# Will this change to a Trainium2 kernel pass its check?

The kernel runs 3 model parts in a row (tinyllama, hgrn, minicpm2) on the 8 cores of one Trainium2 chip. It is written with Tile and Bass and kept as a source tree under src/, which a build step joins into one file. The check builds it, runs it in the instruction-level simulator with the race detector on, and compares the outputs with a reference. The source before the change passes.

## The change

~~~diff
--- a/src/common/stream.py
+++ b/src/common/stream.py
@@ -1,6 +1,6 @@
 from concourse import mybir
 from src.common.ctx import BF16
-RING = 3
+RING = 6
 class Load:
     def __init__(self, name, first, last, pieces, aside=False):
         self.name, self.first, self.last, self.pieces, self.aside = name, first, last, pieces, aside
--- a/src/hgrn/plan.py
+++ b/src/hgrn/plan.py
@@ -10,9 +10,9 @@
     ("z", 256, "gatesA", "mix", 6), ("z_fullA", 2048, "upA", "proj2"), ("z_halfA", 2304, "upA", "proj2"),
     ("z_fullB", 2048, "upA", "proj2"), ("z_halfB", 2304, "upA", "proj2"), ("z_fullT", 384, "upA", "tail"), ("z_halfT", 448, "upA", "tail"),
     ("z_fullD", 1664, "upA", "mix"), ("z_halfD", 1888, "upA", "mix"),
-    ("xn2", 1024, "proj2", "up3", 4), ("xg2", 512, "proj2", "mix", 4), ("xg2_allA", 4096, "upA", "tail"), ("xg2_allB", 4096, "upA", "scores"),
+    ("xn2", 1024, "gatesA", "up3", 4), ("xg2", 512, "gatesA", "mix", 4), ("xg2_allA", 4096, "upA", "tail"), ("xg2_allB", 4096, "upA", "scores"),
     ("xg2_allT", 768, "upA", "tail"), ("xg2_allD", 3328, "qkv3", "proj3"),
-    ("row4", 512, "proj2", "proj3", 4), ("hid2", 1024, "proj2", "up3", 4),
+    ("row4", 512, "gatesB", "proj3", 4), ("hid2", 1024, "gatesB", "up3", 4),
     ("part2", 4096, "tail", "up3", 3), ("part2T", 768, "tail", "up3"),
     ("recv2A", 4096, "upA", "up3"), ("recv2T", 768, "upA", "qkv3"), ("recv2B", 4096, "qkv3", "up3"), ("recv2D", 3328, "qkv3", "up3"),
     ("y1", 1536, "proj2", "fin3"), ("landing", 4096, "qkv3", "fin3"), ("x3", 100, "proj2", "up3"), ("x3_all", 832, "upA", "qkv3"),
@@ -29,7 +29,7 @@
     Load("wg2", "proj", "gatesB", by_ktiles(KT, 640, 2, lambda ins: [(0, ins["hgrn_w_f"]), (256, ins["hgrn_w_u"]), (448, ins["hgrn_w_y"])])),
     Load("wp2", "proj", "mix", rows_192("hgrn_w_o_own")),
     Load("wgu2", "downB", "proj3", _gate_up),
-    Load("wd2", "gatesB", "up3", by_ktiles(4, 1536, 1, lambda ins: [(0, ins["hgrn_w_mdown"])])),
+    Load("wd2", "downB", "up3", by_ktiles(4, 1536, 1, lambda ins: [(0, ins["hgrn_w_mdown"])])),
 ]
 def join_ends(cx):
     for t in cx.stream.arrived["wg2"]:
--- a/src/minicpm2/plan.py
+++ b/src/minicpm2/plan.py
@@ -27,7 +27,7 @@
     return [(t[:], ins["minicpm2_w_down"].rearrange("(k p) n -> p k n", p=120))]
 LOADS = [
     Load("k_past", "downB", "proj2", _past("minicpm2_k_past")),
-    Load("wq3", "gatesB", "qkv3", by_ktiles(KT, 320, 4, lambda ins: [(at, ins["minicpm2_w_" + x]) for at, x in ((0, "q"), (192, "k"), (256, "v"))])),
+    Load("wq3", "tail", "qkv3", by_ktiles(KT, 320, 4, lambda ins: [(at, ins["minicpm2_w_" + x]) for at, x in ((0, "q"), (192, "k"), (256, "v"))])),
     Load("v_past", "tail", "mix", _past("minicpm2_v_past")),
     Load("wp3", "tail", "proj3", rows_192("minicpm2_w_o_own")),
     Load("wgu3", "qkv3", "up3", by_ktiles(KT, 960, 1, lambda ins: [(0, ins["minicpm2_w_gate"]), (480, ins["minicpm2_w_up"])])),
--- a/src/schedule.py
+++ b/src/schedule.py
@@ -14,10 +14,10 @@
 GROUPS = (
     ("mixA", "mixB", "xg1A", "xg1 sums A", "mixC", "xg1B", "xg1 sums B", "xg1C", "xg1 sums C"),
     (
-        "part1A", "y0gA", "y0g sums A", "part1B", "part1C", "y0gB", "y0g sums B", "zA", "y0gC", "y0g sums C", "zB", "zT",
-        "xg2A", "xg2 sums A", "xg2T", "xg2 sums T", "xg2B", "xg2 sums B", "zD", "part2T", "part2A", "x3",
+        "part1A", "y0gA", "y0g sums A", "part1B", "part1C", "y0gB", "y0g sums B", "zA", "y0gC", "y0g sums C", "xg2A",
+        "xg2 sums A", "zB", "zT", "xg2T", "xg2 sums T", "xg2B", "xg2 sums B", "zD", "part2T", "part2A", "x3",
     ),
-    ("y0", "xg2D", "xg2 sums D", "m", "part2B", "x4", "part2D", "y1AB", "y2", "y1C"),
+    ("xg2D", "xg2 sums D", "m", "y0", "x4", "part2B", "part2D", "y2", "y1AB", "y1C"),
 )
 UP, DOWN = (6, 0, 1, 2), (3, 4, 5)
 ORDERED = {getattr(mybir.EngineType, e) for e in ("PE", "Activation", "DVE", "Pool", "SP")}
@@ -35,15 +35,17 @@
         with tc.manual_schedule(engines=ORDERED):
             start(cx)
             tinyllama(cx)
-            minicpm2(cx, *hgrn(cx))
+            minicpm2(cx, hgrn(cx))
             cx.exchange.finish()
 def start(cx):
     consts.warm(cx)
     consts.identity(cx, "ident", BF16)
     consts.identity(cx, "ident32", F32)
     inputs.load(cx)
-    cx.stream.feed("vec_rows", "wo1", "x_own", "own_rows", "bias_o")
-    cx.stream.feed("wgu1", count=5)
+    cx.stream.feed("vec_rows", "wo1")
+    cx.stream.feed("wgu1", count=4)
+    cx.stream.feed("x_own", "own_rows", "bias_o")
+    cx.stream.feed("wgu1", count=3)
     cx.exchange = Exchange(cx, [[(name, EXCHANGES[name]) for name in group] for group in GROUPS])
 def tinyllama(cx):
     consts.build(cx)
@@ -55,7 +57,7 @@
     gates.prepare(cx)
     a, b, c = (project1.run(cx, chunk, n) for n, chunk in enumerate(ALL))
     cx.stream.hold(some(a, 1))
-    cx.stream.feed("wgu1", count=3)
+    cx.stream.feed("wgu1", count=2)
     go(a, woven)
     some(b, 3)
     up, scale = mlp1.up_by_rows(cx, A, (3, 4, 5)), mlp1.row(cx, A)
@@ -64,26 +66,26 @@
     go(b)
     some(up, 6)
     some(scale, 1)
-    some(c, 3)
+    some(up, 3)
     go(scale)
+    scale = mlp1.row(cx, B)
     some(up, 2)
-    go(c)
-    scale = mlp1.row(cx, B)
-    some(up, 3)
     some(scale, 1)
     some(up, 2)
     go(scale, up)
     up, scale = mlp1.up(cx, B, UP), mlp1.row(cx, C)
     some(up, 1)
+    some(c, 3)
+    some(up, 1)
+    go(c, up)
     some(scale, 1)
-    some(up, 1)
-    go(scale, up, mlp1.down(cx, A, DOWN))
+    go(mlp1.down(cx, A, DOWN), scale)
     up, summed = mlp1.up(cx, C, UP), finish1.reduce(cx, A, 3)
     some(up, 2)
     cx.stream.hold(some(up, 1))
     go(summed)
 def hgrn(cx):
-    cx.stream.feed("k_past", "wgu2")
+    cx.stream.feed("k_past", "wgu2", "wd2")
     p2.join_ends(cx)
     go(mlp1.down(cx, B, DOWN), mlp1.down(cx, C, DOWN))
     gated, summed, turning = gates.run(cx, A, (6, 0, 1, 2, 4)), finish1.reduce(cx, B, 5), cache.turn(cx, (3, 5))
@@ -92,56 +94,46 @@
     go(gated, summed)
     some(turning, 2)
     go(scan.run(cx, A, [A]), finish1.reduce(cx, C, 3))
-    some(turning, 8)
-    gated = gates.run(cx, B, (6, 0, 1, 2, 4))
-    cx.stream.hold(some(gated, 1))
-    cx.stream.feed("wd2", "wq3")
-    go(gated)
-    a, b = project2.run(cx, A, A, 3), project2.run(cx, B, B, 4)
-    gated = gates.run(cx, C, (5, 6, 0, 1, 2))
-    some(a, 1)
-    some(gated, 1)
-    go(scan.run(cx, B, [B]), gated)
-    sent = scan.run(cx, C, [TAIL, BODY])
+    some(turning, 5)
+    a = project2.run(cx, A, A, 3)
+    some(a, 2)
+    go(gates.run(cx, B, (6, 0, 1, 2, 4)), a, scan.run(cx, B, [B]), gates.run(cx, C, (5, 6, 0, 1, 2)))
+    up, sent = mlp2.up(cx, A, (4, 2), early=1), scan.run(cx, C, [TAIL, BODY])
+    some(up, 1)
     some(sent, 1)
-    go(a)
+    scale = mlp2.row(cx, A)
+    some(scale, 1)
     qkv3.prepare(cx)
-    go(turning)
-    some(b, 1)
-    go(project2.run(cx, TAIL, C, 6), b, sent)
-    scale, up = mlp2.row(cx, A), mlp2.up(cx, A, (0, 1), early=1)
+    go(turning, scale, project2.run(cx, TAIL, C, 6), project2.run(cx, B, B, 5), up, sent)
+    few, down, scale = mlp2.few(cx, TAIL, (0, 1)), mlp2.down(cx, A, (2, 3, 4)), mlp2.row(cx, B)
+    cx.stream.hold(some(few, 1))
+    cx.stream.feed("wq3", "v_past", "wp3")
+    go(few, down)
     some(scale, 1)
+    go(finish2.reduce(cx, TAIL, TAIL, 5), scale)
+    up = mlp2.up(cx, B, (0, 1))
     some(up, 1)
-    go(scale, up)
-    few, down = mlp2.few(cx, TAIL, (2, 3)), mlp2.down(cx, A, (4, 5, 6))
-    cx.stream.hold(some(few, 1))
-    cx.stream.feed("v_past", "wp3")
-    go(few, down, finish2.reduce(cx, TAIL, TAIL, 2))
-    scale, up, stored = mlp2.row(cx, B, False), mlp2.up(cx, B, (0, 1)), finish1.store(cx, 5)
-    go(scale)
-    some(up, 1)
-    some(stored, 1)
-    return up, stored
-def minicpm2(cx, b, stored):
+    return up
+def minicpm2(cx, b):
     asking, scored, mixed = qkv3.run(cx), scores.run(cx), mix.run(cx)
     cx.stream.hold(some(asking, 1))
     cx.stream.feed("wgu3")
     go(project2.run(cx, BODY, C, 6), asking)
     some(scored, 1)
     cx.stream.feed("wd3")
-    go(b, scored, mixed, stored)
-    scale, d = mlp2.row(cx, BODY, False), mlp2.up(cx, BODY, (4, 5))
-    go(mlp2.down(cx, B, (4, 5, 6)), finish2.reduce(cx, A, A, 1), scale)
-    some(d, 1)
-    go(project3.run(cx), d, mlp2.down(cx, BODY, (4, 5, 6)), finish2.reduce(cx, B, B, 2))
-    raised, stored = mlp3.up(cx), finish2.store(cx, (A, B), 3)
+    go(b, scored, mixed)
+    scale, d, stored = mlp2.row(cx, BODY), mlp2.up(cx, BODY, (4, 5)), finish1.store(cx, 3)
+    go(scale, d)
+    some(stored, 1)
+    go(project3.run(cx), mlp2.down(cx, B, (4, 5, 6)), mlp2.down(cx, BODY, (4, 5, 6)), stored)
+    raised = mlp3.up(cx)
     some(raised, 12)
-    some(stored, 1)
-    go(raised, mlp3.down(cx))
+    go(finish2.reduce(cx, A, A, 1), raised, finish2.reduce(cx, B, B, 2), mlp3.down(cx))
     last = finish3.run(cx)
     some(last, 1)
-    go(finish2.reduce(cx, BODY, BODY, 3), stored)
-    stored = finish2.store(cx, (C,), 2)
-    some(stored, 1)
-    go(last, stored)
+    ab, d = finish2.store(cx, (A, B), 3), finish2.store(cx, (C,), 4)
+    some(ab, 1)
+    go(finish2.reduce(cx, BODY, BODY, 2))
+    some(d, 1)
+    go(last, ab, d)
 
--- a/src/tinyllama/plan.py
+++ b/src/tinyllama/plan.py
@@ -7,12 +7,12 @@
     ("gain32", 64, "in", "attn"), ("wide", 1536, "in", "attn"), ("table", 1536, "in", "attn"), ("wkv", 4096, "in", "attn"),
     ("raw", 768, "in", "attn", 2), ("both", 1536, "in", "attn", 2), ("turned", 2304, "in", "attn"), ("v", 1152, "in", "attn"),
     ("p", 1536, "in", "attn", 4), ("pT", 1536, "in", "attn", 4),
-    ("mixT", 512, "in", "upB", 3), ("mix_all", 4096, "in", "proj", 3),
+    ("mixT", 512, "in", "upB", 3), ("mix_all", 4096, "in", "upB", 3),
     ("xn1", 1024, "proj", "gatesA", 3), ("xg1", 512, "proj", "gatesA", 3),
     ("xg1_allA", 4096, "in", "upA"), ("xg1_allB", 4096, "in", "upB"), ("xg1_allC", 4096, "in", "upC"),
     ("row2", 512, "upA", "upC", 3), ("hid1A", 1536, "upA", "downA"), ("hid1B", 1536, "upB", "downB"), ("hid1C", 1536, "upC", "downB"),
     ("part1", 4096, "downA", "gatesB", 3), ("recv1A", 4096, "upA", "upC"), ("recv1B", 4096, "upA", "gatesA"), ("recv1C", 4096, "upA", "gatesA"),
-    ("y0", 512, "upC", "qkv3", 3), ("y0g", 512, "upC", "tail", 3),
+    ("y0", 512, "upC", "proj3", 3), ("y0g", 512, "upC", "tail", 3),
     ("y0g_allA", 4096, "upA", "gatesA"), ("y0g_allB", 4096, "upA", "gatesB"), ("y0g_allC", 4096, "upA", "gatesB"),
 ]
 def _p_major(name, chunk):
@@ -41,11 +41,11 @@
 LOADS = [
     Load("gain1", "in", "attn", [([128, KT], _gain)]),
     Load("angles", "in", "attn", [([128, 2, TT, 32], _angles)]),
-    Load("x_own", "in", "proj", [([128, TT, 256], _own)]),
+    Load("x_own", "in", "upB", [([128, TT, 256], _own)]),
     Load("x1", "in", "attn", [([128, 2048], _x_piece(tile)) for tile in range(TT)]),
     Load("raw_kv", "in", "attn", [([128, 2, KT, 64], _kv_piece)]),
     Load("wq", "in", "attn", [([128, 4, 256], _p_major("tinyllama_w_q", 4)(k)) for k in range(0, KT, 4)]),
-    Load("wo1", "in", "proj", by_ktiles(KT, 256, 4, lambda ins: [(0, ins["tinyllama_w_o"])])),
+    Load("wo1", "in", "upB", by_ktiles(KT, 256, 4, lambda ins: [(0, ins["tinyllama_w_o"])])),
     Load("wgu1", "in", "upC", by_ktiles(KT, 2 * HIDDEN + 64, 1, lambda ins: [(0, ins["tinyllama_w_gate"]), (HIDDEN + 64, ins["tinyllama_w_up"])])),
     Load("wd1", "proj", "downB", _down + [([128, 1, 2048], _down_last, _pad)]),
 ]
~~~

## Review

No result stands before this one; the diff moves tile lifetimes in three plan files, the ring length RING in src/common/stream.py, the exchange order in src/schedule.py and the phase bodies. How does src/schedule.py before the change create the pools, name the phases and run the bodies?

~~~text
$ cat -n src/schedule.py | sed -n '1,80p'
1	from concourse import bass, mybir
2	from src.common import arena, consts, matmul, vectors
3	from src.common.chunks import A, ALL, B, BODY, C, TAIL
4	from src.common.ctx import BF16, F32, Ctx
5	from src.common.exchange import Exchange
6	from src.common.stream import Stream
7	from src.common.weave import run as go, some
8	from src.tinyllama import plan as p1, inputs, qkv as qkv1, attention, project as project1, mlp as mlp1, finish as finish1
9	from src.hgrn import plan as p2, gates, scan, project as project2, mlp as mlp2, finish as finish2
10	from src.minicpm2 import plan as p3, cache, qkv as qkv3, scores, mix, project as project3, mlp as mlp3, finish as finish3
11	LOADS = vectors.LOADS + p1.LOADS + p2.LOADS + p3.LOADS
12	BUFFERS = consts.BUFFERS + p1.BUFFERS + p2.BUFFERS + p3.BUFFERS + [b for load in LOADS for b in load.buffers()]
13	EXCHANGES = p1.EXCHANGES | p2.EXCHANGES | p3.EXCHANGES
14	GROUPS = (
15	    ("mixA", "mixB", "xg1A", "xg1 sums A", "mixC", "xg1B", "xg1 sums B", "xg1C", "xg1 sums C"),
16	    (
17	        "part1A", "y0gA", "y0g sums A", "part1B", "part1C", "y0gB", "y0g sums B", "zA", "y0gC", "y0g sums C", "zB", "zT",
18	        "xg2A", "xg2 sums A", "xg2T", "xg2 sums T", "xg2B", "xg2 sums B", "zD", "part2T", "part2A", "x3",
19	    ),
20	    ("y0", "xg2D", "xg2 sums D", "m", "part2B", "x4", "part2D", "y1AB", "y2", "y1C"),
21	)
22	UP, DOWN = (6, 0, 1, 2), (3, 4, 5)
23	ORDERED = {getattr(mybir.EngineType, e) for e in ("PE", "Activation", "DVE", "Pool", "SP")}
24	def run(tc, ins, outs):
25	    places = arena.solve(BUFFERS)
26	    with tc.tile_pool(name="arena", bufs=1) as sbuf, tc.psum_pool(name="banks", bufs=1) as psum:
27	        cx = Ctx(tc, dict(ins), outs, sbuf, psum, places)
28	        owned = bass.ds((cx.pid % 6) * 256, 256)
29	        for name in ("hgrn_w_o", "minicpm2_w_o"):
30	            cx.ins[name + "_own"] = cx.ins[name][:, owned]
31	        for name in vectors.OWNED:
32	            cx.ins[name + "_own"] = cx.ins[name][owned]
33	        cx.ins["tinyllama_x_own"] = cx.ins["tinyllama_x"][:, bass.ds(cx.pid * 256, 256)]
34	        cx.stream = Stream(cx, LOADS)
35	        with tc.manual_schedule(engines=ORDERED):
36	            start(cx)
37	            tinyllama(cx)
38	            minicpm2(cx, *hgrn(cx))
39	            cx.exchange.finish()
40	def start(cx):
41	    consts.warm(cx)
42	    consts.identity(cx, "ident", BF16)
43	    consts.identity(cx, "ident32", F32)
44	    inputs.load(cx)
45	    cx.stream.feed("vec_rows", "wo1", "x_own", "own_rows", "bias_o")
46	    cx.stream.feed("wgu1", count=5)
47	    cx.exchange = Exchange(cx, [[(name, EXCHANGES[name]) for name in group] for group in GROUPS])
48	def tinyllama(cx):
49	    consts.build(cx)
50	    qkv1.prepare(cx)
51	    matmul.keep_warm(cx, 7168, 4)
52	    woven = attention.run(cx)
53	    some(woven, 1)
54	    vectors.turn(cx)
55	    gates.prepare(cx)
56	    a, b, c = (project1.run(cx, chunk, n) for n, chunk in enumerate(ALL))
57	    cx.stream.hold(some(a, 1))
58	    cx.stream.feed("wgu1", count=3)
59	    go(a, woven)
60	    some(b, 3)
61	    up, scale = mlp1.up_by_rows(cx, A, (3, 4, 5)), mlp1.row(cx, A)
62	    cx.stream.hold(some(up, 1))
63	    cx.stream.feed("wgu1", "wd1", "wg2", "wp2")
64	    go(b)
65	    some(up, 6)
66	    some(scale, 1)
67	    some(c, 3)
68	    go(scale)
69	    some(up, 2)
70	    go(c)
71	    scale = mlp1.row(cx, B)
72	    some(up, 3)
73	    some(scale, 1)
74	    some(up, 2)
75	    go(scale, up)
76	    up, scale = mlp1.up(cx, B, UP), mlp1.row(cx, C)
77	    some(up, 1)
78	    some(scale, 1)
79	    some(up, 1)
80	    go(scale, up, mlp1.down(cx, A, DOWN))
~~~

Line 25 of src/schedule.py takes the places from arena.solve, so src/common/arena.py is the home of tile placement. How does it turn the first and last phase of a tile into an address, and what happens when the bytes run out?

~~~text
$ cat -n src/common/arena.py | sed -n '1,33p'
1	import random
2	from src.common.timeline import STAGE
3	LIMIT = 207 * 1024
4	ALIGN = 32
5	TRIES = 4000
6	def solve(buffers):
7	    rows = []
8	    for name, size, first, last, *slots in buffers:
9	        step, slots = -(-size // ALIGN) * ALIGN, slots[0] if slots else 1
10	        rows.append((step * slots, name, STAGE[first], STAGE[last], step, slots))
11	    assert len({r[1] for r in rows}) == len(rows), "two buffers share a name"
12	    tops = []
13	    for seed in range(TRIES):
14	        shuffle = random.Random(seed)
15	        weight = {r[1]: r[0] * (r[3] - r[2] + 2) * shuffle.uniform(0.4, 1.0) for r in rows}
16	        places, top = _place(sorted(rows, key=lambda r: (-weight[r[1]], r[1])))
17	        if top <= LIMIT:
18	            return places
19	        tops.append(top)
20	    raise AssertionError(f"no room: {min(tops)}; needed by stage {_needed(rows)}")
21	def _place(rows):
22	    placed, places = [], {}
23	    for total, name, first, last, step, slots in rows:
24	        at = 0
25	        for low, high in sorted((o, o + t) for o, t, f, l in placed if f <= last and first <= l):
26	            if at + total <= low:
27	                break
28	            at = max(at, high)
29	        placed.append((at, total, first, last))
30	        places[name] = (at, step, slots)
31	    return places, max(o + t for o, t, _, _ in placed)
32	def _needed(rows):
33	    return {stage: sum(r[0] for r in rows if r[2] <= n <= r[3]) for stage, n in STAGE.items()}
~~~

Line 5 of src/schedule.py named src/common/exchange.py, and the diff reorders GROUPS of src/schedule.py, which Exchange receives. How do sends, semaphores and waits depend on the order inside a group?

~~~text
$ cat -n src/common/exchange.py | sed -n '1,80p'
1	from concourse import mybir
2	from concourse.replica_groups import get_cc_xor_peer_info
3	from src.common.ctx import F32
4	GROUPS = [list(range(8))]
5	ARMS = 256
6	FROM_ALL = "recv3"
7	DRAM = "dram"
8	SLOTS = 64
9	LOOSE = 6
10	ROWS = "R p f -> S p R f"
11	class Exchange:
12	    def __init__(self, cx, groups):
13	        self.cx, self.groups, self.at, self.todo, self.unread = cx, groups, -1, [], {}
14	        self._open_next()
15	    def _open_next(self):
16	        self.at += 1
17	        if self.at == len(self.groups):
18	            return
19	        cx, group = self.cx, self.groups[self.at]
20	        self.todo = [name for name, _ in group]
21	        self._settle()
22	        landing = [self._landing(*tile) for _, tiles in group for tile in tiles]
23	        slots = SLOTS if self.at == 0 else 2 * len(group)
24	        self.opening = cx.tc.collective(replica_groups=GROUPS, shared_outs=landing, sems=slots, stream=f"group{self.at % 2}")
25	        self.cc = self.opening.__enter__()
26	        self.free = list(self.cc.sems)
27	    def _landing(self, buffer, chunk, shape, dtype):
28	        cx = self.cx
29	        if buffer != DRAM:
30	            tile = cx.tile(buffer, shape, dtype, chunk)
31	            if buffer == FROM_ALL:
32	                cx.nc.gpsimd.memset(tile[:], 0.0)
33	            return tile[:]
34	        cx.live[DRAM + chunk] = cx.nc.dram_tensor(f"landing_{chunk}", list(shape), dtype)
35	        return cx[DRAM + chunk][:, :, :]
36	    def _sent(self, name):
37	        assert self.todo.pop(0) == name, name
38	        if not self.todo:
39	            self.opening.__exit__(None, None, None)
40	            self._open_next()
41	    def _settle(self, loose=LOOSE):
42	        for key in list(self.unread)[: max(len(self.unread) - loose, 0)]:
43	            cc, slot, count, sources = self.unread.pop(key)
44	            cc.wait_inc(slot, count, acquire_for_writing=sources, block_collective=True)
45	    def finish(self):
46	        self._settle(0)
47	    def hold(self, instruction):
48	        cx = self.cx
49	        gate = cx.nc.gpsimd.memset(cx.tile("tiny", [1, 1], F32)[:], 0.0)
50	        how = mybir.DependencyInfo(mybir.DependencyClass.Sync, mybir.DependencyReason.DATA)
51	        cx.tc.add_manual_dep(gate.ins, instruction.ins.name, how, reason="one exchange after the other")
52	    def send(self, name, parts, form="repeat"):
53	        assert self.todo[0] == name, (self.todo, name)
54	        self._settle()
55	        cc, arrived, read = self.cc, self.free.pop(), self.free.pop()
56	        total = 0
57	        for dst, src, pattern in parts:
58	            total += cc.remote_dma_broadcast_einops(dst, src, remote_sem=arrived, local_sem=read, **{form: pattern})
59	        cc.wait_inc(arrived, total, acquire=[dst for dst, _, _ in parts])
60	        count = len(parts) * self.cx.nc.gpsimd.remote_dma_broadcast_local_sem_inc
61	        self.unread[name] = (cc, read, count, [src for _, src, _ in parts])
62	        self._sent(name)
63	    def send_192(self, name, full, half, sent_full, sent_half):
64	        self.send(name, [(full, sent_full, ROWS), (half[0:64, 1:9], sent_half, ROWS), (half[64:128, 0:8], sent_half, ROWS)])
65	    def send_words(self, name, dst, src):
66	        self.send(name, [(dst[:].bitcast(F32), src[:].bitcast(F32), ROWS)])
67	    def send_to_rank0(self, name, dst, slot, src):
68	        assert self.todo[0] == name, (self.todo, name)
69	        cx, cc, arrived = self.cx, self.cc, self.free.pop()
70	        for arm in cx.tc.SwitchCoreId([mybir.EngineType.Pool], n=ARMS):
71	            rank = arm.logical % 8
72	            peer = _route(arm, rank, 0)
73	            for to, what in zip(slot(rank), src):
74	                cc.remote_dma(to, what, remote_sem=arrived, pid=peer.peer_pid, routing_id=peer.peer_routing_id, dma_engine_mask=peer.peer_dma_mask)
75	            if rank == 0:
76	                engines = len(src) * sum(bin(_route(arm, r, 0).peer_dma_mask).count("1") for r in range(8))
77	                cc.wait_inc(arrived, engines, acquire=[dst])
78	        self._sent(name)
79	def _route(arm, sender, receiver):
80	    return get_cc_xor_peer_info(arm.logical - arm.logical % 8 + sender, sender ^ receiver, node_id_4=arm.node_id_4)
~~~

Exchange.send asserts todo[0] against the name; placement in arena.solve keeps overlapping stages apart. Hazards: send order, bytes, reads past a tile's last stage, semaphore count, late writes. arena.solve reads STAGE from src/common/timeline.py. Which stages are there, and in what order do they stand for the moved ends gatesA, gatesB, upB, proj2, proj3, tail and qkv3?

~~~text
$ cat -n src/common/timeline.py | sed -n '1,14p'
1	NAMES = (
2	    "in", "attn",
3	    "proj",
4	    "upA", "upB", "downA", "upC",
5	    "downB",
6	    "gatesA",
7	    "gatesB",
8	    "proj2",
9	    "tail",
10	    "qkv3", "scores", "mix", "proj3",
11	    "up3", "fin3",
12	)
13	STAGE = {name: n for n, name in enumerate(NAMES)}
14	FIRST, LAST = NAMES[0], NAMES[-1]
~~~

Line 9 of src/schedule.py named src/hgrn/mlp.py, whose row loses its third argument in the changed bodies and whose few and up take other bank tuples. Which banks, sends and tiles do row, up, few and down touch at each yield?

~~~text
$ cat -n src/hgrn/mlp.py | sed -n '1,64p'
1	from src.common import glu, matmul, norm, pipeline
2	from src.common.ctx import ACT, ALU, BF16, F32
3	from src.hgrn.config import D, KT, OWNERS
4	def row(cx, whole, on_pool=True):
5	    return norm.gathered_row(cx, cx["sums_allxg2" + whole.name][:OWNERS], D, "row4", (7,), whole.name, on_pool)
6	def up(cx, part, ring, early=0):
7	    x, n = cx["xg2_all" + part.name], part.n
8	    hid = cx.tile("hid2", [128, 4, n], BF16, part.name)
9	    ktiles = [(k, x[:, k // 2, (k % 2) * n : (k % 2) * n + n]) for k in range(KT)]
10	    waiting = []
11	    for i in (0, 2):
12	        ps = cx.bank([128, 2, 2, n], F32, ring)
13	        for j in range(2):
14	            for side in range(2):
15	                at = side * 512 + (i + j) * 128
16	                last = matmul.accumulate(cx, [(ps[:, j, side], lambda k, at=at: cx.stream.ktile("wgu2", k)[:, at : at + 128])], ktiles)
17	        waiting.append((i, ps))
18	        if i >= 2 * early:
19	            for j, ps in waiting:
20	                glu.gated(cx, ps[:], cx["row4" + part.name][:], hid[:, j : j + 2, :])
21	            waiting = []
22	        yield last
23	def down(cx, part, ring):
24	    hid, n = cx["hid2" + part.name], part.n
25	    out = cx.tile("part2", [128, 8, 2, n], BF16, part.name)
26	    cx.nc.gpsimd.memset(out[:, OWNERS:], 0.0)
27	    def weights(s, m, k):
28	        at = s * 256 + m * 128
29	        return cx.stream.ktile("wd2", k)[:, at : at + 128]
30	    used = [hid, *cx.stream.arrived["wd2"]]
31	    pipeline.sums(cx, "down2", [128, 2, n], ring, OWNERS, [(k, hid[:, k, :]) for k in range(4)], weights, used, (out, lambda s: out[:, s]))
32	    yield
33	    _send(cx, part, out)
34	    yield
35	def _send(cx, part, out):
36	    recv = cx["recv2" + part.name]
37	    cx.exchange.send("part2" + part.name, [(recv[:], out[:].rearrange("p s m t -> p s (m t)"), "R p S f -> S p R f")], form="rearrange")
38	def few(cx, part, banks):
39	    nc, x, n, scale = cx.nc, cx["xg2_all" + part.name], part.n, row(cx, part)
40	    hid = cx.tile("hid2", [128, 4, n], BF16, part.name)
41	    ktiles = [(k, x[:, k // 2, (k % 2) * n : (k % 2) * n + n]) for k in range(KT)]
42	    ps = cx.bank([128, 2, 4, n], F32, (banks[0],))
43	    for tile in range(8):
44	        side, i = tile // 4, tile % 4
45	        if tile in (1, 7):
46	            next(scale)
47	        at = side * 512 + i * 128
48	        last = matmul.accumulate(cx, [(ps[:, side, i], lambda k: cx.stream.ktile("wgu2", k)[:, at : at + 128])], ktiles)
49	    by = cx["row4" + part.name][:].unsqueeze(1).to_broadcast([128, 8, n])
50	    pre, side = cx.tile("pre", [128, 2, 4, n], F32), cx.tile("side", [128, 4, n], BF16)
51	    nc.vector.tensor_tensor(out=pre[:].rearrange("p s i t -> p (s i) t"), in0=ps[:].rearrange("p s i t -> p (s i) t"), in1=by, op=ALU.mult)
52	    nc.scalar.activation(out=side[:], in_=pre[:, 0], func=ACT.Silu)
53	    nc.vector.tensor_tensor(out=hid[:], in0=side[:], in1=pre[:, 1], op=ALU.mult)
54	    yield last
55	    out = cx.tile("part2", [128, 8, 2, n], BF16, part.name)
56	    nc.gpsimd.memset(out[:, OWNERS:], 0.0)
57	    ps = cx.bank([128, OWNERS, 2, n], F32, (banks[1],))
58	    for s in range(OWNERS):
59	        for m in range(2):
60	            at = s * 256 + m * 128
61	            matmul.accumulate(cx, [(ps[:, s, m], lambda k: cx.stream.ktile("wd2", k)[:, at : at + 128])], [(k, hid[:, k, :]) for k in range(4)])
62	    nc.vector.tensor_copy(out[:, :OWNERS], ps[:])
63	    _send(cx, part, out)
64	    yield
~~~

In src/hgrn/plan.py the diff moves xn2, xg2, row4, hid2 and wd2. Which stages and sizes do the tiles of the middle layer have, and which exchanges does it declare?

~~~text
$ cat -n src/hgrn/plan.py | sed -n '1,47p'
1	from src.common.chunks import A, B, BODY, TAIL
2	from src.common.ctx import BF16, F32
3	from src.common.stream import Load, by_ktiles
4	from src.hgrn.config import KT
5	BUFFERS = [
6	    ("half_bias", 8, "in", "gatesB"), ("ones_row", 256, "in", "mix"),
7	    ("row3", 512, "gatesA", "gatesB", 2), ("gate_pre", 512, "gatesA", "gatesB", 2), ("gate_tanh", 512, "gatesA", "gatesB", 2),
8	    ("keep", 512, "gatesA", "proj2", 4), ("leave", 512, "gatesA", "gatesB", 2), ("feed", 512, "gatesA", "proj2", 4),
9	    ("lift2", 512, "gatesA", "gatesB", 2), ("side2", 256, "gatesA", "proj2", 4), ("trail", 512, "gatesA", "proj2", 4),
10	    ("z", 256, "gatesA", "mix", 6), ("z_fullA", 2048, "upA", "proj2"), ("z_halfA", 2304, "upA", "proj2"),
11	    ("z_fullB", 2048, "upA", "proj2"), ("z_halfB", 2304, "upA", "proj2"), ("z_fullT", 384, "upA", "tail"), ("z_halfT", 448, "upA", "tail"),
12	    ("z_fullD", 1664, "upA", "mix"), ("z_halfD", 1888, "upA", "mix"),
13	    ("xn2", 1024, "proj2", "up3", 4), ("xg2", 512, "proj2", "mix", 4), ("xg2_allA", 4096, "upA", "tail"), ("xg2_allB", 4096, "upA", "scores"),
14	    ("xg2_allT", 768, "upA", "tail"), ("xg2_allD", 3328, "qkv3", "proj3"),
15	    ("row4", 512, "proj2", "proj3", 4), ("hid2", 1024, "proj2", "up3", 4),
16	    ("part2", 4096, "tail", "up3", 3), ("part2T", 768, "tail", "up3"),
17	    ("recv2A", 4096, "upA", "up3"), ("recv2T", 768, "upA", "qkv3"), ("recv2B", 4096, "qkv3", "up3"), ("recv2D", 3328, "qkv3", "up3"),
18	    ("y1", 1536, "proj2", "fin3"), ("landing", 4096, "qkv3", "fin3"), ("x3", 100, "proj2", "up3"), ("x3_all", 832, "upA", "qkv3"),
19	]
20	def rows_192(name):
21	    def fill(ins, t):
22	        src = ins[name]
23	        whole = src.rearrange("(c r) n -> r c n", r=192)
24	        pairs = src.rearrange("(j h r) n -> h r j n", h=2, r=192)
25	        return [(t[:, 0:8], whole[0:128]), (t[0:64, 8:12], pairs[0, 128:192]), (t[64:128, 8:12], pairs[1, 128:192])]
26	    return [([128, KT, 256], fill)]
27	_gate_up = by_ktiles(KT, 1024, 1, lambda ins: [(0, ins["hgrn_w_mgate"]), (512, ins["hgrn_w_mup"])])
28	LOADS = [
29	    Load("wg2", "proj", "gatesB", by_ktiles(KT, 640, 2, lambda ins: [(0, ins["hgrn_w_f"]), (256, ins["hgrn_w_u"]), (448, ins["hgrn_w_y"])])),
30	    Load("wp2", "proj", "mix", rows_192("hgrn_w_o_own")),
31	    Load("wgu2", "downB", "proj3", _gate_up),
32	    Load("wd2", "gatesB", "up3", by_ktiles(4, 1536, 1, lambda ins: [(0, ins["hgrn_w_mdown"])])),
33	]
34	def join_ends(cx):
35	    for t in cx.stream.arrived["wg2"]:
36	        cx.nc.scalar.copy(t[:, :, 192:256], t[:, :, 384:448])
37	def _part(c):
38	    return {
39	        "z": [("z_full", c.name, [128, 8, c.n], BF16), ("z_half", c.name, [128, 9, c.n], BF16)],
40	        "xg2": [("xg2_all", c.name, [128, 8, 2 * c.n], BF16)],
41	        "xg2 sums ": [("sums_all", "xg2" + c.name, [8, c.n], F32)],
42	        "part2": [("recv2", c.name, [128, 8, 2 * c.n], BF16)],
43	    }
44	EXCHANGES = {name + c.name: tiles for c in (A, B, TAIL, BODY) for name, tiles in _part(c).items()}
45	EXCHANGES["y1AB"] = [("dram", "y1AB", [8, 128, 512], BF16)]
46	EXCHANGES["y1C"] = [("landing", "y1C", [128, 8, 256], BF16)]
47	EXCHANGES["x3"] = [("x3_all", "", [128, 8, 50], BF16)]
~~~

Down and few send after a first yield in src/hgrn/mlp.py. Each send must meet todo[0]: in which order does run of src/common/weave.py step its generators?

~~~text
$ cat -n src/common/weave.py | sed -n '1,9p'
1	def run(*stages):
2	    for stage in stages:
3	        for _ in stage:
4	            pass
5	def some(stage, units):
6	    out = None
7	    for _ in range(units):
8	        out = next(stage, None)
9	    return out
~~~

Line 1 to 4 of src/common/weave.py answer it: run exhausts one generator before it steps the next. Project2 now takes two steps for A before the gates of B, and runs for B between the two steps of scan C. Which tiles, banks and sends does src/hgrn/project.py use, and between which yields?

~~~text
$ cat -n src/hgrn/project.py | sed -n '1,20p'
1	from src.common import matmul, residual
2	from src.common.chunks import within
3	from src.common.ctx import F32
4	from src.tinyllama.project import kept
5	def run(cx, chunk, whole, bank):
6	    nc, n = cx.nc, chunk.n
7	    y = cx["y0" + whole.name][:, :, within(chunk, whole)]
8	    ps = cx.bank([128, 2, n], F32, (bank,))
9	    nc.tensor.matmul(ps[:], lhsT=cx["ident"][:], rhs=y, start=True, stop=False)
10	    for m in range(2):
11	        nc.tensor.matmul(ps[:, m], lhsT=cx.stream.arrived["bias_o"][0][:, m * 128 : m * 128 + 128], rhs=cx["ones_row"][:, :n], start=False, stop=False)
12	    targets = [(ps[:, m], lambda k, m=m: cx.stream.ktile("wp2", k)[:, m * 128 : m * 128 + 128]) for m in range(2)]
13	    last = matmul.accumulate(cx, targets, ktiles(cx["z_full" + chunk.name], cx["z_half" + chunk.name]), first=False)
14	    yield last
15	    residual.gather(cx, chunk, kept(cx, chunk, ps, "hgrn_g_m", "xg2", "xn2"), "xg2")
16	    yield
17	    residual.send_sums(cx, chunk, "xg2")
18	    yield
19	def ktiles(full, half):
20	    return [(k, full[:, k, :]) for k in range(8)] + [(8 + j, half[:, 2 * j + 1, :]) for j in range(4)]
~~~

Project2 yields after its product, after xg2 and after its sums. Chunk C of project1 now runs inside mlp1.up on banks 6, 0, 1, 2. Which bank does src/tinyllama/project.py hold between its yields?

~~~text
$ cat -n src/tinyllama/project.py | sed -n '1,25p'
1	from src.common import matmul, residual
2	from src.common.ctx import ACT, BF16, F32
3	from src.tinyllama.config import KT
4	def run(cx, chunk, bank):
5	    nc, mix, own, n = cx.nc, cx["mix_all" + chunk.name], cx.stream.arrived["x_own"][0], chunk.n
6	    ps = cx.bank([128, 2, n], F32, (bank,))
7	    for m in range(2):
8	        nc.tensor.matmul(ps[:, m], lhsT=own[:, chunk.lo // 128, m * 128 : m * 128 + 128], rhs=cx["ident"][:], start=m == 0, stop=False)
9	    targets = [(ps[:, m], lambda k, m=m: cx.stream.ktile("wo1", k)[:, m * 128 : m * 128 + 128]) for m in range(2)]
10	    ktiles = [(k, mix[:, k // 2, (k % 2) * n : (k % 2) * n + n]) for k in range(KT)]
11	    yield matmul.accumulate(cx, targets, ktiles[:1], first=False, last=False)
12	    last = matmul.accumulate(cx, targets, ktiles[1:], first=False)
13	    sent = kept(cx, chunk, ps, "tinyllama_g_m", "xg1", "xn1")
14	    yield last
15	    residual.gather(cx, chunk, sent, "xg1")
16	    yield
17	    residual.send_sums(cx, chunk, "xg1")
18	    yield
19	def kept(cx, chunk, ps, gain, name, to):
20	    nc, n = cx.nc, chunk.n
21	    sent = residual.with_gain(cx, chunk, ps[:], gain, name)
22	    sq, xn = cx.tile("sq", [128, 2, n], BF16, name + chunk.name), cx.tile(to, [128, 2, n], F32, chunk.name)
23	    nc.scalar.activation(out=sq[:], in_=ps[:], func=ACT.Square)
24	    nc.scalar.copy(xn[:], ps[:])
25	    return sent
~~~

Project1 holds bank n for chunk n, so C holds bank 2. Room remains open, since mix_all, wo1 and x_own now last through upB. Which constant tiles of src/common/consts.py are live there?

~~~text
$ cat -n src/common/consts.py | sed -n '1,26p'
1	from src.common.ctx import ALU, BF16, F32
2	from src.common.timeline import FIRST, LAST
3	MASKED = -(2.0**100)
4	BUFFERS = [
5	    ("ident", 256, FIRST, LAST),
6	    ("ident32", 512, FIRST, LAST),
7	    ("ones32", 512, FIRST, LAST),
8	    ("ones", 2, FIRST, LAST),
9	    ("power", 4, FIRST, LAST),
10	    ("warm", 1024, FIRST, LAST),
11	    ("turn", 256, FIRST, "attn"),
12	    ("dup", 512, FIRST, "attn"),
13	    ("mask", 256, FIRST, "attn"),
14	    ("vec", 34 * 4, FIRST, LAST),
15	    ("tiny", 32, FIRST, LAST, 40),
16	    ("sums", 512, "proj", "proj3", 4),
17	    ("sums_all", 512, FIRST, "proj3", 10),
18	    ("pre", 2048, "upA", "proj3", 2),
19	    ("side", 512, "upA", "proj3", 2),
20	    ("lift", 256, "upA", "proj3", 2),
21	    ("sq", 512, "proj", "qkv3", 3),
22	    ("y_own", 1536, "proj2", LAST, 2),
23	]
24	def _diagonal(nc, t, value, base, columns):
25	    nc.gpsimd.affine_select(out=t, in_=t, compare_op=ALU.not_equal, fill=value, base=base, pattern=[[-1, columns]], channel_multiplier=1)
26	def identity(cx, name, dtype):
~~~

Sums_all has ten slots for ten sums exchanges. Whether the arena finds room is open, and upA is one stage to count: the loads wgu1 and wd1 and the buffers of the first layer are still unread. Which sizes have they in src/tinyllama/plan.py, and into which memory does the y0 exchange land?

~~~text
$ cat -n src/tinyllama/plan.py | sed -n '1,66p'
1	from src.common.chunks import ALL
2	from src.common.ctx import BF16, F32
3	from src.common.stream import Load, by_ktiles
4	from src.tinyllama.config import HIDDEN, KT, TT
5	BUFFERS = [
6	    ("junk", 4096, "in", "attn"), ("h1", 12288, "in", "attn"),
7	    ("gain32", 64, "in", "attn"), ("wide", 1536, "in", "attn"), ("table", 1536, "in", "attn"), ("wkv", 4096, "in", "attn"),
8	    ("raw", 768, "in", "attn", 2), ("both", 1536, "in", "attn", 2), ("turned", 2304, "in", "attn"), ("v", 1152, "in", "attn"),
9	    ("p", 1536, "in", "attn", 4), ("pT", 1536, "in", "attn", 4),
10	    ("mixT", 512, "in", "upB", 3), ("mix_all", 4096, "in", "proj", 3),
11	    ("xn1", 1024, "proj", "gatesA", 3), ("xg1", 512, "proj", "gatesA", 3),
12	    ("xg1_allA", 4096, "in", "upA"), ("xg1_allB", 4096, "in", "upB"), ("xg1_allC", 4096, "in", "upC"),
13	    ("row2", 512, "upA", "upC", 3), ("hid1A", 1536, "upA", "downA"), ("hid1B", 1536, "upB", "downB"), ("hid1C", 1536, "upC", "downB"),
14	    ("part1", 4096, "downA", "gatesB", 3), ("recv1A", 4096, "upA", "upC"), ("recv1B", 4096, "upA", "gatesA"), ("recv1C", 4096, "upA", "gatesA"),
15	    ("y0", 512, "upC", "qkv3", 3), ("y0g", 512, "upC", "tail", 3),
16	    ("y0g_allA", 4096, "upA", "gatesA"), ("y0g_allB", 4096, "upA", "gatesB"), ("y0g_allC", 4096, "upA", "gatesB"),
17	]
18	def _p_major(name, chunk):
19	    def piece(k):
20	        def fill(ins, t):
21	            return [(t[:], ins[name].rearrange("(p kt) n -> p kt n", kt=KT)[:, k : k + chunk])]
22	        return fill
23	    return piece
24	def _kv_piece(ins, t):
25	    return [(t[:, i], ins["tinyllama_w_" + x].rearrange("(p kt) n -> p kt n", kt=KT)) for i, x in enumerate("kv")]
26	def _down_last(ins, t):
27	    return [(t[0:64, 0], ins["tinyllama_w_down"][640:704])]
28	def _pad(nc, t):
29	    nc.vector.memset(t[64:128, 0], 0.0)
30	_down = by_ktiles(5, 2048, 1, lambda ins: [(0, ins["tinyllama_w_down"][0:640])])
31	def _x_piece(tile):
32	    def fill(ins, t):
33	        return [(t[:], ins["tinyllama_x"][tile * 128 : tile * 128 + 128])]
34	    return fill
35	def _gain(ins, t):
36	    return [(t[:], ins["tinyllama_g_a"].rearrange("(p kt) -> p kt", kt=KT))]
37	def _angles(ins, t):
38	    return [(t[:, i], ins["tinyllama_" + x].rearrange("(t p) e -> p t e", p=128)) for i, x in enumerate(("cos", "sin"))]
39	def _own(ins, t):
40	    return [(t[:], ins["tinyllama_x_own"].rearrange("(t p) d -> p t d", p=128))]
41	LOADS = [
42	    Load("gain1", "in", "attn", [([128, KT], _gain)]),
43	    Load("angles", "in", "attn", [([128, 2, TT, 32], _angles)]),
44	    Load("x_own", "in", "proj", [([128, TT, 256], _own)]),
45	    Load("x1", "in", "attn", [([128, 2048], _x_piece(tile)) for tile in range(TT)]),
46	    Load("raw_kv", "in", "attn", [([128, 2, KT, 64], _kv_piece)]),
47	    Load("wq", "in", "attn", [([128, 4, 256], _p_major("tinyllama_w_q", 4)(k)) for k in range(0, KT, 4)]),
48	    Load("wo1", "in", "proj", by_ktiles(KT, 256, 4, lambda ins: [(0, ins["tinyllama_w_o"])])),
49	    Load("wgu1", "in", "upC", by_ktiles(KT, 2 * HIDDEN + 64, 1, lambda ins: [(0, ins["tinyllama_w_gate"]), (HIDDEN + 64, ins["tinyllama_w_up"])])),
50	    Load("wd1", "proj", "downB", _down + [([128, 1, 2048], _down_last, _pad)]),
51	]
52	def join_end(cx, k):
53	    t = cx.stream.arrived["wgu1"][k]
54	    cx.nc.scalar.copy(t[:, :, HIDDEN : HIDDEN + 64], t[:, :, 2 * HIDDEN :])
55	def _third(c):
56	    every = [128, 8, 2 * c.n]
57	    return {
58	        "mix": [("mix_all", c.name, every, BF16)],
59	        "xg1": [("xg1_all", c.name, every, BF16)],
60	        "xg1 sums ": [("sums_all", "xg1" + c.name, [8, c.n], F32)],
61	        "part1": [("recv1", c.name, every, BF16)],
62	        "y0g": [("y0g_all", c.name, every, BF16)],
63	        "y0g sums ": [("sums_all", "y0g" + c.name, [8, c.n], F32)],
64	    }
65	EXCHANGES = {name + c.name: tiles for c in ALL for name, tiles in _third(c).items()}
66	EXCHANGES["y0"] = [("dram", "y0", [8, 128, 768], BF16)]
~~~

UpA sums to about 207968 bytes. Up A holds bank 4 across the first step of scan C and cache.turn. Scan C is still unread: the gates of C stand before its first step and project2 B between its two steps. Which z slots, carried tiles and sends has src/hgrn/scan.py before each yield?

~~~text
$ cat -n src/hgrn/scan.py | sed -n '1,19p'
1	from src.common.chunks import within
2	from src.common.ctx import ALU, BF16, F32
3	def run(cx, chunk, parts):
4	    nc, n, sent = cx.nc, chunk.n, []
5	    before = cx.live.get("trails", [None, None])
6	    trails = []
7	    for (keep, feed, side), last in zip(cx["channels" + chunk.name], before):
8	        rows = keep.shape[0]
9	        trail, z = cx.tile("trail", [rows, n], F32), cx.tile("z", [rows, n], BF16)
10	        start = 0.0 if last is None else last[:, -1:]
11	        nc.vector.tensor_tensor_scan(out=trail[:], data0=keep[:], data1=feed[:], initial=start, op0=ALU.mult, op1=ALU.add)
12	        nc.vector.tensor_tensor(out=z[:], in0=trail[:], in1=side[:], op=ALU.mult)
13	        sent.append(z)
14	        trails.append(trail)
15	    cx.live["trails"] = trails
16	    for part in parts:
17	        tokens, name = within(part, chunk), part.name
18	        cx.exchange.send_192("z" + name, cx["z_full" + name], cx["z_half" + name], *(z[:, tokens] for z in sent))
19	        yield
~~~

Scan allocates two z tiles per chunk at line 9 of src/hgrn/scan.py, six for three chunks, which fill the six slots, and sends once before each yield. The arena's packing at upA and the semaphore total with RING 6 remain open. Does the changed kernel pass the check?

## Verdict

1. The change moves project1 C into up B, two steps of project2 A before gates B, up A before prepare and the y0 store after mix; windows, GROUPS and RING follow.
2. Send order: run in weave.py is sequential, and the sends of scan, project2, few and down meet todo[0] of exchange.py line 53 in the new GROUPS order.
3. Windows: project1 C ends before up C and down A, matching upB for mix_all, wo1 and x_own.
4. Banks: up A holds 4 while turn takes 3 and 5 and project2 takes 6 and 5.
5. Sources: LOOSE is 6, and the two sends that follow are each settled seven sends later. part1C, the 14th send, is settled at the 21st, before prepare; y0g C, the 18th, at the 25th, before group three opens.
6. Open: RING's semaphore total was not read.
7. Weightiest risk: room at upA, where 22016 bytes (mix_all 12288, wo1 8192, x_own 1536) now stay. Packing by 4000 seeds likely fits.

Forecast: passes.

## The check

~~~text
tile_stack_tinyllama_hgrn_minicpm2.py: 42 modules, 1564 lines
Relative error of output 0 in the simulator: 5.338e-03
Relative error of output 1 in the simulator: 7.062e-03
Relative error of output 2 in the simulator: 7.231e-03
1 passed
~~~

## What the pass rests on

The check passed with all three outputs in tolerance, so packing, order and banks held. The new up A keeps bank 4 ungated (early=1) while turn takes 3 and 5, project2 TAIL 6 and project2 B 5. What do the docs say happens when a tile is allocated over one still to be read?

~~~text
$ grep -rnE 'waiting for tile slot|deadlock|[Rr]eleased? (when|after|at|once)|last (use|access|read)|overlap.*offset|offset.*overlap' docs
(library or docs, not printed)
~~~

The grep pointed to docs/trainium-docs/programming-models/02-tile.md line 48, which says that tiles placed with an offset may overlap and that the first write of such a tile waits for the last use of the tiles written before it on the same bytes. How is a read of the older tile treated when it stands later in the program than that first write?

~~~text
$ cat -n docs/trainium-docs/programming-models/02-tile.md | sed -n '44,56p'
(library or docs, not printed)
~~~

A cycle could arise where the last use of the older tile stands, in the fixed order of an engine, behind work that needs the first write. Is the free bank 4 of the early up A what keeps project2 TAIL, on bank 6, from such a cycle?

The change starts mlp2.up A before row A and project2 TAIL; with early=1 its first product stays ungated in bank 4 until the second step, which go runs after project2 TAIL and B. Bank 4 is taken by none of turn (3, 5), TAIL (6), B (5) or row (7). On bank 6, the first matmul of TAIL should wait for the gating of that product, while the gating stands behind TAIL's own vector work in the fixed DVE order, so the scheduler should find a cycle.

~~~diff
--- a/src/schedule.py
+++ b/src/schedule.py
@@ -98,7 +98,7 @@
     a = project2.run(cx, A, A, 3)
     some(a, 2)
     go(gates.run(cx, B, (6, 0, 1, 2, 4)), a, scan.run(cx, B, [B]), gates.run(cx, C, (5, 6, 0, 1, 2)))
-    up, sent = mlp2.up(cx, A, (4, 2), early=1), scan.run(cx, C, [TAIL, BODY])
+    up, sent = mlp2.up(cx, A, (6, 2), early=1), scan.run(cx, C, [TAIL, BODY])
     some(up, 1)
     some(sent, 1)
     scale = mlp2.row(cx, A)
~~~

Deadlock at the build: Tile's scheduler likely reports core 0 stuck waiting for a tile slot of bank6, with the matmul of project2 TAIL in src/hgrn/project.py at the head of PE.

~~~text
tile_stack_tinyllama_hgrn_minicpm2.py: 42 modules, 1564 lines
E   concourse.bass_interp.DeadlockException: Deadlock detected!
E   Tile bank6_3043 (needed by I-3044, InstMatmult from src/hgrn/project.py:9) is waiting for a slot of tag 'offset=12288 bytes=2048 bufs=1 align_bytes=32' of pool 'banks' (bufs=1); all of that tag's slots are held by bank6_2894.
E   If the tiles on a line above must be live at the same time, raise bufs= for their tag or give some of them another tag.
E   If tiles on the same bytes must be live at the same time, give one of them other bytes, for example with offset= or a larger ring window.
Core 0 deadlocked waiting for tile slot bank6_3043 (space=PSUM, bytes=262144, tag=Some("offset=12288 bytes=2048 bufs=1 align_bytes=32_banks_98")) in I-3044
(cores stuck: [0]; every core's waits and its program are in check.log)
1 failed
~~~

## Why

The changed kernel passed. In src/schedule.py, mlp2.up for chunk A takes its first step before project2 TAIL; with early=1, src/hgrn/mlp.py gates that product only in the second step, which go runs after project2 TAIL and B. Line 48 of docs/trainium-docs/programming-models/02-tile.md lets tiles placed by offset overlap, a tile's first write waiting for the last use of tiles written earlier on its bytes. With banks (6, 2) for (4, 2), Tile's scheduler deadlocked at the build: the matmul at src/hgrn/project.py line 9 needed the slot held by bank6_2894, likely the ungated product. The runs do not isolate stage windows, GROUPS order or RING. To carry away: up A passed when no project2 between its first product and the gating took that product's bank, and failed when project2 TAIL took it.

Read before the verdict: src/schedule.py:1-80, src/common/arena.py:1-33, src/common/exchange.py:1-80, src/common/timeline.py:1-14, src/hgrn/mlp.py:1-64, src/hgrn/plan.py:1-47, src/common/weave.py:1-9, src/hgrn/project.py:1-20, src/tinyllama/project.py:1-25, src/common/consts.py:1-26, src/tinyllama/plan.py:1-66, src/hgrn/scan.py:1-19.
